# Will this change to a Trainium2 kernel pass its check?

The kernel runs 3 model parts in a row (bertl, olmo1, exaone) on the 8 cores of one Trainium2 chip. It is written with Tile and Bass and kept as a source tree under src/, which a build step joins into one file. The check builds it, runs it in the instruction-level simulator with the race detector on, and compares the outputs with a reference. The source before the change passes.

## The change

~~~diff
--- /dev/null
+++ b/src/common/first.py
@@ -0,0 +1,21 @@
+from concourse import mybir
+from concourse.replica_groups import get_cc_xor_peer_info
+from src.common.base import CORES
+def to_first(k, cc, i, recv, sends):
+    for arm in k.tc.SwitchCoreId([mybir.EngineType.Pool], n=128):
+        rank = arm.logical % CORES
+        if rank:
+            peer = get_cc_xor_peer_info(arm.logical, rank)
+            for dst, src in sends(rank):
+                cc.remote_dma(dst, src, remote_sem=cc.sems[i], pid=peer.peer_pid, routing_id=peer.peer_routing_id, dma_engine_mask=peer.peer_dma_mask)
+        else:
+            cc.wait_entry_barrier(synchronizes=[])
+            masks = [get_cc_xor_peer_info(arm.logical ^ r, r).peer_dma_mask for r in range(1, CORES)]
+            total = sum(mask.bit_count() * len(sends(r + 1)) for r, mask in enumerate(masks))
+            cc.wait_inc(cc.sems[i], total, acquire=[recv])
+class Stores:
+    def __init__(self, k):
+        self.k, self.pid = k, k.nc.sync.partition_id()
+    def put(self, out, src):
+        self.k.nc.sync.dma_start(out=out, in_=src, cond=self.pid == 0)
+
--- a/src/olmo1/plan.py
+++ b/src/olmo1/plan.py
@@ -31,6 +31,7 @@
             (f"o_ht{n}", (173 + i) * KB, (P, 512), BF, "o_out", "o_ffnA"),
             (f"o_hg{n}", (176 + 8 * i) * KB, (P, 8, 512), BF, "o_out", "o_ffnA" if n == "A" else "o_upB"),
             (f"o_st{n}", 205 * KB + 832 + 64 * i, (P, 12), F32, "o_out", "o_out"),
+            (f"o_all{n}", (51 + 8 * i) * KB, (P, 8, 512), BF, "e_out", "end"),
             (f"o_y1{n}", (164 + i) * KB, (P, 512), BF, "o_close" + n, "end"),
         ]
     for i in range(2):
--- a/src/schedule.py
+++ b/src/schedule.py
@@ -3,7 +3,8 @@
 from src.bertl.config import GROUPS
 from src.common import consts
 from src.common.base import BF
-from src.common.exchange import gather, gather_dram, meeting, scatter
+from src.common.exchange import gather, meeting, scatter
+from src.common.first import Stores, to_first
 from src.exaone import attend as e_attend, close as e_close, ffn as e_ffn, keys as e_keys, loads as e_loads, out as e_out
 from src.exaone import plan as e_plan, qkv as e_qkv
 from src.olmo1 import attend as o_attend, close as o_close, enter as o_enter, ffn as o_ffn, fold as o_fold, loads as o_loads, out as o_out
@@ -14,6 +15,7 @@
     for table in (consts.table("start", "end"), b_plan.table(), o_plan.table(), e_plan.table()):
         arena.place(table, LIFE)
 def run(k):
+    k.stores = Stores(k)
     bertl(k)
     olmo1(k)
     group_b(k)
@@ -59,10 +61,10 @@
     t = k.t
     o_loads.gate_up(k, gate=k.pe[0])
     o_qkv.run(k)
-    y0 = [k.nc.dram_tensor(f"y0{n}", [8, 128, w], BF) for n, w in (("A", 512), ("B", 256))]
-    with meeting(k, y0) as m:
+    y0 = {n: k.nc.dram_tensor(f"y0{n}", [8, 128, g.width], BF) for n, g in GROUPS}
+    with meeting(k, list(y0.values()), "first") as m:
         for i, n in enumerate("AB"):
-            gather_dram(m, i, y0[i][:, :, :], t[f"b_y0{n}"][:])
+            to_first(k, m, i, y0[n][:, :, :], lambda r: [(y0[n][r, :, :], t[f"b_y0{n}"][:])])
     o_loads.gain(k)
     o_attend.run(k)
     with meeting(k, [t["o_got0"], t["o_got1"]]) as m:
@@ -77,22 +79,29 @@
     e_loads.attention(k)
     e_loads.past(k, "v")
     o_ffn.gate_up(k, "A", 0, 8)
-    for buf, first, i, w in ((y0[0], 256, 64, 512), (y0[1], 0, 32, 256)):
-        for q in range(1024 // w):
-            k.nc.sync.dma_start(out=k.outs[0][first : first + 8 * i, q * w : (q + 1) * w].rearrange("(r i) c -> r i c", i=i), in_=buf[:, q * i : (q + 1) * i, :])
+    for n, g in GROUPS:
+        store_y0(k, g, 256 if n == "A" else 0, t[f"b_y0{n}"], y0[n])
     with meeting(k, [t["o_yg0"], t["o_yg1"]]) as m:
         for c in range(2):
             o_ffn.down(k, "A", 8 * c, 8 * c + 8)
             scatter(m, c, t[f"o_yg{c}"][:], t[f"o_yp{c}"][:])
+def store_y0(k, g, at, own, others):
+    for q in range(g.parts):
+        part, col = slice(q * g.tok, (q + 1) * g.tok), slice(q * g.width, (q + 1) * g.width)
+        k.stores.put(k.outs[0][at : at + g.tok, col], own[part, :])
+        rest = k.outs[0][at + g.tok : at + 8 * g.tok, col].rearrange("(r i) c -> r i c", i=g.tok)
+        k.stores.put(rest, others[1:8, part, :])
 def send_rows(k, n):
-    y1 = k.nc.dram_tensor(f"y1{n}", [8, 128, 512], BF)
-    with meeting(k, [y1]) as m:
-        gather_dram(m, 0, y1[:, :, :], k.t[f"o_y1{n}"][:])
-    return y1
-def store_rows(k, n, y1):
+    t = k.t
+    with meeting(k, [t[f"o_all{n}"]], "first") as m:
+        to_first(k, m, 0, t[f"o_all{n}"][:], lambda r: [(t[f"o_all{n}"][:, r, :], t[f"o_y1{n}"][:])])
+def store_rows(k, n):
+    t = k.t
     for q in range(4):
-        dst = k.outs[1][:, q * 512 : q * 512 + 512].rearrange("(r n i) c -> n r i c", n=2, i=32)
-        k.nc.sync.dma_start(out=dst["AB".index(n)], in_=y1[:, q * 32 : q * 32 + 32, :])
+        part = slice(32 * q, 32 * q + 32)
+        dst = k.outs[1][:, q * 512 : q * 512 + 512].rearrange("(r n i) c -> n i r c", n=2, i=32)["AB".index(n)]
+        k.stores.put(dst[:, 0, :], t[f"o_y1{n}"][part, :])
+        k.stores.put(dst[:, 1:8, :], t[f"o_all{n}"][part, 1:8, :])
 def group_b(k):
     t = k.t
     e_loads.small(k)
@@ -134,13 +143,13 @@
     with meeting(k, [t["o_yg1"]]) as m:
         o_ffn.down(k, "B", 14, 16)
         scatter(m, 0, t["o_yg1"][:], t["o_yp1"][:])
-    y1a = send_rows(k, "A")
+    send_rows(k, "A")
     e_out.total(k, "m", "e_parts1")
     e_out.add_norm(k, "m", 32)
     o_close.run(k, "B")
-    y1b = send_rows(k, "B")
+    send_rows(k, "B")
     e_close.run(k)
-    store_rows(k, "A", y1a)
-    k.nc.sync.dma_start(out=k.outs[2][:, :], in_=t["e_row"][:].rearrange("i h p c -> i (h p c)"))
-    store_rows(k, "B", y1b)
+    store_rows(k, "A")
+    k.stores.put(k.outs[2][:, :], t["e_row"][:].rearrange("i h p c -> i (h p c)"))
+    store_rows(k, "B")
 
~~~

## Review

The diff replaces gather_dram by to_first, sending y0 and y1 only to core 0, and adds o_all tiles from e_out to end. How do meeting, gather, gather_dram and scatter in src/common/exchange.py send, count and wait, and does meeting take a third argument such as "first"?

~~~text
$ cat -n src/common/exchange.py | sed -n '1,15p'
1	from contextlib import contextmanager
2	from src.common.base import GROUP
3	@contextmanager
4	def meeting(k, recvs, stream=None):
5	    with k.tc.collective(replica_groups=GROUP, shared_outs=[r[:] for r in recvs], sems=len(recvs), stream=stream) as cc:
6	        yield cc
7	def scatter(cc, i, recv, send):
8	    n = cc.remote_dma_broadcast_einops(recv, send, remote_sem=cc.sems[i], rearrange="R p S f -> S p R f")
9	    cc.wait_inc(cc.sems[i], n, acquire=[recv])
10	def gather(cc, i, recv, send):
11	    n = cc.remote_dma_broadcast_einops(recv, send, remote_sem=cc.sems[i], repeat="R p f -> S p R f")
12	    cc.wait_inc(cc.sems[i], n, acquire=[recv])
13	def gather_dram(cc, i, recv, send):
14	    n = cc.remote_dma_broadcast_einops(recv, send, remote_sem=cc.sems[i], repeat="R p f -> S R p f")
15	    cc.wait_inc(cc.sems[i], n, acquire=[recv])
~~~

In which order do the meetings, sends and stores run in the first part of src/schedule.py, and what are the phase names around e_out and end?

~~~text
$ cat -n src/schedule.py | sed -n '1,80p'
1	from src.bertl import attend as b_attend, close as b_close, ffn as b_ffn, flip as b_flip, loads as b_loads, out as b_out
2	from src.bertl import plan as b_plan
3	from src.bertl.config import GROUPS
4	from src.common import consts
5	from src.common.base import BF
6	from src.common.exchange import gather, gather_dram, meeting, scatter
7	from src.exaone import attend as e_attend, close as e_close, ffn as e_ffn, keys as e_keys, loads as e_loads, out as e_out
8	from src.exaone import plan as e_plan, qkv as e_qkv
9	from src.olmo1 import attend as o_attend, close as o_close, enter as o_enter, ffn as o_ffn, fold as o_fold, loads as o_loads, out as o_out
10	from src.olmo1 import plan as o_plan, qkv as o_qkv, tables as o_tables
11	LIFE = ["start", "b_flip", "b_qkv", "b_attend", "b_out", "e_keys", "b_up", "b_down", "b_close", "o_enter", "o_qkv", "o_attend", "o_out"]
12	LIFE += ["o_ffnA", "o_closeA", "e_qkv", "e_attend", "e_flip", "e_mix", "o_upB", "e_out", "e_norm", "e_ffn", "o_downB", "o_closeB", "e_close", "end"]
13	def place(k, arena):
14	    for table in (consts.table("start", "end"), b_plan.table(), o_plan.table(), e_plan.table()):
15	        arena.place(table, LIFE)
16	def run(k):
17	    bertl(k)
18	    olmo1(k)
19	    group_b(k)
20	def bertl(k):
21	    t = k.t
22	    b_loads.first(k)
23	    consts.make(k.nc, t)
24	    b_loads.vectors(k)
25	    o_loads.first(k)
26	    b_loads.second(k)
27	    o_loads.projections(k)
28	    e_loads.past(k, "k")
29	    b_flip.run(k)
30	    o_tables.run(k)
31	    b_attend.run(k)
32	    with meeting(k, [t["b_got"]]) as m:
33	        scatter(m, 0, t["b_got"][:], t["b_mix"][:])
34	    o_fold.run(k, "q")
35	    b_out.project(k)
36	    with meeting(k, [t["b_xgA"], t["b_xgB"]]) as m:
37	        for i, (n, g) in enumerate(GROUPS):
38	            b_out.norm(k, n, g)
39	            gather(m, i, t[f"b_xg{n}"][:], t[f"b_x1t{n}"][:])
40	    e_keys.run(k)
41	    o_fold.run(k, "k")
42	    o_fold.run(k, "v")
43	    o_loads.output(k, 0, 16, gate=k.pe[0])
44	    b_ffn.up(k, "A")
45	    with meeting(k, [t[f"b_yg{i}"] for i in range(3)]) as m:
46	        for i in range(2):
47	            b_ffn.down(k, "A", 4 * i, 4 * i + 4, t[f"b_yp{i}"])
48	            scatter(m, i, t[f"b_yg{i}"][:], t[f"b_yp{i}"][:])
49	        b_ffn.up(k, "B")
50	        b_ffn.down(k, "B", 0, 8, t["b_yp2"])
51	        scatter(m, 2, t["b_yg2"][:], t["b_yp2"][:])
52	    b_close.run(k, "A", ["b_yg0", "b_yg1"])
53	    with meeting(k, [t["o_ng"]]) as m:
54	        o_enter.run(k)
55	        gather(m, 0, t["o_ng"][:], t["o_nt"][:])
56	    b_close.run(k, "B", ["b_yg2"])
57	    o_enter.residual(k)
58	def olmo1(k):
59	    t = k.t
60	    o_loads.gate_up(k, gate=k.pe[0])
61	    o_qkv.run(k)
62	    y0 = [k.nc.dram_tensor(f"y0{n}", [8, 128, w], BF) for n, w in (("A", 512), ("B", 256))]
63	    with meeting(k, y0) as m:
64	        for i, n in enumerate("AB"):
65	            gather_dram(m, i, y0[i][:, :, :], t[f"b_y0{n}"][:])
66	    o_loads.gain(k)
67	    o_attend.run(k)
68	    with meeting(k, [t["o_got0"], t["o_got1"]]) as m:
69	        for h in range(2):
70	            scatter(m, h, t[f"o_got{h}"][:], t[f"o_mix{h}"][:])
71	    o_out.project(k)
72	    with meeting(k, [t["o_hgA"], t["o_hgB"]]) as m:
73	        for i, n in enumerate("AB"):
74	            o_out.norm(k, n)
75	            gather(m, i, t[f"o_hg{n}"][:], t[f"o_ht{n}"][:])
76	    o_loads.down(k, gate=k.pe[0])
77	    e_loads.attention(k)
78	    e_loads.past(k, "v")
79	    o_ffn.gate_up(k, "A", 0, 8)
80	    for buf, first, i, w in ((y0[0], 256, 64, 512), (y0[1], 0, 32, 256)):
~~~

The read of src/common/exchange.py showed that meeting takes a stream argument and that each wait_inc uses a count returned by the broadcast. Hazards to open: wrong total, stream mixing, shared bytes of o_all, and cond on the store. Where does the library define these calls?

~~~text
$ grep -rnE 'def (collective|remote_dma|remote_dma_broadcast_einops|wait_inc|wait_entry_barrier|SwitchCoreId|get_cc_xor_peer_info|partition_id|dma_start)\b' lib/concourse
(library or docs, not printed)
~~~

The diff places o_allA at 51 KB and o_allB at 59 KB, from e_out to end, in src/olmo1/plan.py. Which other tiles does this table place near those bytes, and during which phases?

~~~text
$ cat -n src/olmo1/plan.py | sed -n '1,38p'
1	from src.common.arena import KB
2	from src.common.base import BF, F32, P
3	def wo_life(i):
4	    return "b_qkv" if i < 3 else "b_out" if i < 12 else "b_up"
5	def table():
6	    rows = [(f"o_raw{n}", at * KB, (P, 16, 256), BF, "start", "b_up") for n, at in zip("qkv", (19, 27, 85))]
7	    rows += [("o_wf", 163 * KB, (P, 8, 768), BF, "b_out", "o_qkv"), ("o_fold", 175 * KB, (P, 4, 256), F32, "b_out", "b_up")]
8	    rows += [(f"o_cs{i}", (179 + i) * KB, (P, 4, P), BF, "start", "b_flip") for i in range(2)]
9	    rows += [("vecs", 181 * KB, (48, P), BF, "start", "b_flip"), ("cols", 205 * KB + 512, (P, 48), F32, "b_flip", "end")]
10	    rows += [("o_cst", 193 * KB, (P, 2, 512), BF, "b_flip", "o_qkv")]
11	    rows += [("o_n0", 96 * KB, (P, 512), BF, "b_close", "o_enter"), ("o_nt", 97 * KB, (P, 512), BF, "b_close", "o_enter")]
12	    rows += [("o_ng", 175 * KB, (P, 8, 512), BF, "o_enter", "o_qkv")]
13	    rows += [("o_rope", 183 * KB, (P, 4, 512), BF, "o_qkv", "o_qkv")]
14	    rows += [(f"o_{n}{h}", (187 + 2 * h + i) * KB, (P, 512), BF, "o_qkv", "o_attend") for h in range(2) for i, n in enumerate("qk")]
15	    rows += [("o_v", 191 * KB, (P, 4, 256), BF, "o_qkv", "o_attend")]
16	    rows += [("o_p", 183 * KB, (P, 4, 512), BF, "o_attend", "o_attend"), ("o_pT", 195 * KB, (P, 3, 512), BF, "o_attend", "o_attend")]
17	    rows += [(f"o_mix{h}", (198 + h) * KB, (P, 8, 64), BF, "o_attend", "o_out") for h in range(2)]
18	    rows += [(f"o_got{h}", (200 + h) * KB, (P, 8, 64), BF, "o_attend", "o_out") for h in range(2)]
19	    rows += [("o_sm", 205 * KB + 704, (P, 4, 4), F32, "o_attend", "o_attend"), ("o_st0", 205 * KB + 768, (P, 12), F32, "b_close", "o_enter")]
20	    rows += [(f"o_wo{i}", (99 + 4 * i) * KB, (P, 2048), BF, wo_life(i), "o_out") for i in range(16)]
21	    rows += [(f"o_wg{i}", (35 + 4 * i) * KB, (P, 2, 1024), BF, "o_qkv", "o_upB") for i in range(8)]
22	    rows += [(f"o_wu{i}", (67 + 4 * i) * KB, (P, 2, 1024), BF, "o_qkv", "o_upB") for i in range(8)]
23	    rows += [(f"o_wd{j}", (99 + 4 * j) * KB, (P, 2048), BF, "o_ffnA", "o_downB") for j in range(8)]
24	    rows += [("o_gm", 175 * KB, (P, 512), BF, "o_attend", "o_out"), ("o_hid", 131 * KB, (P, 8, 256), BF, "o_ffnA", "o_downB")]
25	    rows += [("o_sg", 163 * KB, (P, 2, 256), BF, "o_ffnA", "o_upB")]
26	    for i, n in enumerate("AB"):
27	        rows += [
28	            (f"o_yd{n}", (202 + i) * KB, (P, 512), BF, "o_enter", "o_out"),
29	            (f"o_x1{n}", (167 + 2 * i) * KB, (P, 512), F32, "o_out", "o_close" + n),
30	            (f"o_h2{n}", (171 + i) * KB, (P, 512), BF, "o_out", "o_out"),
31	            (f"o_ht{n}", (173 + i) * KB, (P, 512), BF, "o_out", "o_ffnA"),
32	            (f"o_hg{n}", (176 + 8 * i) * KB, (P, 8, 512), BF, "o_out", "o_ffnA" if n == "A" else "o_upB"),
33	            (f"o_st{n}", 205 * KB + 832 + 64 * i, (P, 12), F32, "o_out", "o_out"),
34	            (f"o_y1{n}", (164 + i) * KB, (P, 512), BF, "o_close" + n, "end"),
35	        ]
36	    for i in range(2):
37	        rows += [(f"o_yp{i}", (135 + 4 * i) * KB, (P, 8, 256), BF, "o_ffnA", "o_closeB"), (f"o_yg{i}", (143 + 4 * i) * KB, (P, 8, 256), BF, "o_ffnA", "o_closeB")]
38	    return rows
~~~

The lines of src/schedule.py give the phase list LIFE and the placement of four tables. Which exaone tiles does src/exaone/plan.py place between 51 KB and 67 KB in the phases from e_out to end?

~~~text
$ cat -n src/exaone/plan.py | sed -n '1,24p'
1	from src.common.arena import KB
2	from src.common.base import BF, F32, P
3	def table():
4	    rows = [(f"e_kp{i}", (69 + 4 * i) * KB, (P, 4, 8, 64), BF, "start", "e_keys") for i in range(4)]
5	    rows += [(f"e_kT{i}", (3 + 4 * i) * KB, (P, 4, 512), BF, "e_keys", "e_attend") for i in range(4)]
6	    rows += [(f"e_vp{i}", (19 + 4 * i) * KB, (P, 4, 8, 64), BF, "b_down", "e_mix") for i in range(4)]
7	    rows += [("e_w", 151 * KB, (P, 16, 384), BF, "o_ffnA", "e_qkv"), ("e_wo", 192 * KB, (P, 2, 2048), BF, "o_ffnA", "e_out")]
8	    rows += [("e_wg", 3 * KB, (P, 16, 512), BF, "e_flip", "e_ffn"), ("e_wu", 19 * KB, (P, 16, 512), BF, "o_upB", "e_ffn")]
9	    rows += [("e_wd", 35 * KB, (P, 4, 2048), BF, "e_out", "e_close"), ("e_row", 67 * KB, (16, 2, P, 8), BF, "e_close", "e_close")]
10	    rows += [("e_xs", 166 * KB, (P, 256), BF, "o_closeA", "e_qkv"), ("e_xg", 176 * KB, (P, 8, 256), BF, "o_closeA", "e_qkv")]
11	    rows += [("e_gqk", 171 * KB, (16, 5, 64), BF, "o_closeA", "e_qkv"), ("e_cs", 171 * KB + 640, (16, 2, 32), BF, "o_closeA", "e_qkv")]
12	    rows += [("e_q", 180 * KB, (16, 5, 64), F32, "e_qkv", "e_qkv"), ("e_sq", 181 * KB + 256, (16, 5, 64), F32, "e_qkv", "e_qkv")]
13	    rows += [("e_qd", 182 * KB + 512, (16, 5, 2, 64), BF, "e_qkv", "e_attend"), ("e_rs", 166 * KB + 512, (16, 8), F32, "e_qkv", "e_qkv")]
14	    rows += [("e_vn", 166 * KB + 544, (16, 64), BF, "e_qkv", "e_mix"), ("e_qT", 205 * KB, (P, 5, 16), BF, "e_attend", "e_attend")]
15	    rows += [("e_qb", 200 * KB, (P, 16, 16, 4), BF, "e_attend", "e_attend"), ("e_p", 202 * KB, (64, 2, 4, P), BF, "e_attend", "e_flip")]
16	    rows += [("e_pT", 204 * KB, (P, 8, 64), BF, "e_flip", "e_mix"), ("e_sm", 166 * KB + 672, (64, 8), F32, "e_attend", "e_attend")]
17	    rows += [("e_pnm", 166 * KB + 704, (64, 16), BF, "e_attend", "e_flip"), ("e_pn", 166 * KB + 736, (16, 64), BF, "e_flip", "e_mix")]
18	    rows += [("e_mT", 166 * KB + 864, (P, 2, 16), BF, "e_mix", "e_out")]
19	    rows += [("e_x1", 172 * KB, (P, 256), F32, "e_qkv", "e_close"), ("e_x1h", 173 * KB, (P, 256), BF, "e_norm", "e_close")]
20	    rows += [("e_part", 173 * KB + 512, (P, 256), BF, "e_out", "e_close"), ("e_sq2", 174 * KB, (P, 256), F32, "e_out", "e_close")]
21	    rows += [("e_t", 175 * KB, (P, 256), F32, "e_out", "e_close"), ("e_ss", 205 * KB + 160, (P, 2, 16), F32, "e_out", "e_close")]
22	    rows += [("e_parts0", 176 * KB, (P, 8, 256), BF, "e_out", "e_norm"), ("e_parts1", 180 * KB, (P, 8, 256), BF, "e_ffn", "e_close")]
23	    rows += [("e_sg", 171 * KB + 768, (P, 4, 16), BF, "e_ffn", "e_ffn"), ("e_hid", 171 * KB + 896, (P, 4, 16), BF, "e_ffn", "e_ffn")]
24	    return rows
~~~

o_wg4 to o_wg7 lie at 51 to 67 KB until o_upB and e_wd ends at 51 KB, as far as these two plans show. The grep in lib/ pointed to lib/concourse/tile.py line 2266 for collective. How does it build the entry barrier and allocate semaphores, and what does its stream argument change for the order against other collectives?

~~~text
$ cat -n lib/concourse/tile.py | sed -n '2266,2345p'
(library or docs, not printed)
~~~

The grep in lib/ pointed to lib/concourse/replica_groups.py line 551 for get_cc_xor_peer_info. Which XOR distances, and what mask and routing id, does it return for arm.logical, and is the mask the one whose bits the receiver counts?

~~~text
$ cat -n lib/concourse/replica_groups.py | sed -n '545,620p'
(library or docs, not printed)
~~~

The read of collective reached tile.py line 2324 for _collective_alloc, whose opening speaks of a ring of slots and of barrier semaphores per stream. How does it order a new entry against earlier collectives, their slots and the shared tiles?

~~~text
$ cat -n lib/concourse/tile.py | sed -n '2345,2424p'
(library or docs, not printed)
~~~

The docstring of _collective_alloc asks for alternate_barrier_sems where the transfers of a body leave some cores of a group untied to others; y1A and y1B in stream "first" send to core 0 alone. Which waits does the ready signal take, and would a core that announces no arrivals be held before the signal for y1B?

~~~text
$ cat -n lib/concourse/tile.py | sed -n '2424,2503p'
(library or docs, not printed)
~~~

tile.py 2424 to 2491 gives the first signal slots to wait for and the shared tiles. Which meetings does the whole of src/ open, and do the exaone and olmo1 code between the two y1 sends open another?

~~~text
$ grep -rnE 'meeting\(|collective\(|send_rows|remote_|barrier' src
src/schedule.py:32:    with meeting(k, [t["b_got"]]) as m:
src/schedule.py:36:    with meeting(k, [t["b_xgA"], t["b_xgB"]]) as m:
src/schedule.py:45:    with meeting(k, [t[f"b_yg{i}"] for i in range(3)]) as m:
src/schedule.py:53:    with meeting(k, [t["o_ng"]]) as m:
src/schedule.py:63:    with meeting(k, y0) as m:
src/schedule.py:68:    with meeting(k, [t["o_got0"], t["o_got1"]]) as m:
src/schedule.py:72:    with meeting(k, [t["o_hgA"], t["o_hgB"]]) as m:
src/schedule.py:83:    with meeting(k, [t["o_yg0"], t["o_yg1"]]) as m:
src/schedule.py:87:def send_rows(k, n):
src/schedule.py:89:    with meeting(k, [y1]) as m:
src/schedule.py:101:    with meeting(k, [t["e_xg"]], "e") as m:
src/schedule.py:118:    with meeting(k, [t["e_parts0"]], "e") as m:
src/schedule.py:121:    with meeting(k, [t["o_yg0"]]) as m:
src/schedule.py:131:    with meeting(k, [t["e_parts1"]], "e") as m:
src/schedule.py:134:    with meeting(k, [t["o_yg1"]]) as m:
src/schedule.py:137:    y1a = send_rows(k, "A")
src/schedule.py:141:    y1b = send_rows(k, "B")
src/common/exchange.py:4:def meeting(k, recvs, stream=None):
src/common/exchange.py:5:    with k.tc.collective(replica_groups=GROUP, shared_outs=[r[:] for r in recvs], sems=len(recvs), stream=stream) as cc:
src/common/exchange.py:8:    n = cc.remote_dma_broadcast_einops(recv, send, remote_sem=cc.sems[i], rearrange="R p S f -> S p R f")
src/common/exchange.py:11:    n = cc.remote_dma_broadcast_einops(recv, send, remote_sem=cc.sems[i], repeat="R p f -> S p R f")
src/common/exchange.py:14:    n = cc.remote_dma_broadcast_einops(recv, send, remote_sem=cc.sems[i], repeat="R p f -> S R p f")
~~~

The grep lists the meetings of the whole source: between send_rows at 137 and 141 there is none, so no meeting there ties all cores. Does lib/ say that the simulator detects a signal counted by an earlier barrier wait?

~~~text
$ grep -rnE 'semaphore race|SemaphoreRace|sem_race|alternate_barrier_sems=|race.*(monotonic|semaphore)|sim_assert_convergent' lib/concourse
(library or docs, not printed)
~~~

Bytes are closed for o_all as far as the olmo1 and exaone plans show. Does the check stop on the barrier semaphores of stream "first"?

## Verdict

1. The change sends y0 and y1 to rank 0 alone, in stream "first", and stores on pid 0.
2. Memory: o_allA and o_allB take 51 to 67 KB from e_out. o_wg4 to o_wg7 end at o_upB, e_wd ends at 51 KB, and e_row starts at 67 KB. Closed, as far as these two plans show.
3. Arrivals: rank 0 counts the bits of each sender's own mask (replica_groups.py line 563), waits at the entry barrier and acquires the receive buffer. The cond on the sync queue and unwritten outputs on other cores stay open.
4. Before, each gather announced arrivals on every core. Now a core other than 0 announces none in these bodies.
5. The docstring of _collective_alloc asks for alternate_barrier_sems in such a case; exchange.py line 5 does not pass it. Between y0 and y1A default-stream meetings tie the cores. Between y1A and y1B no meeting stands (schedule.py lines 137 to 141), and the ready signal (lines 2482 to 2491) waits for announced slots and shared tiles.
6. A fast core's y1B signal can thus meet a slow core's y1A barrier wait on the same semaphore. This weighs most: a semaphore race.

Forecast: semaphore race.

## The check

~~~text
tile_stack_bertl_olmo1_exaone.py: 38 modules, 1478 lines
E   concourse.bass_interp.WorkerRaceCondition: Worker process crashed during simulation: 1 (exit code 1), 2 (exit code 1), 3 (exit code 1), 4 (exit code 1), 5 (exit code 1), 6 (exit code 1), 7 (exit code 1), 8 (exit code 1)
E   Worker 1 raised bass_rust.SemaphoreRace: core 5 (I-4788) increments semaphore 254:monotonic_254 from 32 to 34 and is ordered neither after Pool (I-6817)'s wait for it >= 32 nor after core 3 (I-4472) (incremented it to 18), core 5 (I-4472) (incremented it to 20), core 4 (I-4472) (incremented it to 22), core 2 (I-4472) (incremented it to 24), core 7 (I-4472) (incremented it to 26), core 6 (I-4472) (incremented it to 28), core 1 (I-4472) (incremented it to 30), core 0 (I-4472) (incremented it to 32), which that wait counted: on hardware it may land first and be what that wait saw instead.
E   (The other workers' errors are in this exception's `raised`, and on stderr.)
1 failed
~~~

## Finding the cause

The check did stop on semaphore monotonic_254: core 5's increment from 32 to 34 is not ordered after the Pool wait for 32 that the message names. tile.py lines 2363 to 2369 describe two barrier sets taken in turn for bodies that leave cores untied. Does passing alternate_barrier_sems for stream "first" let the check pass?

Eight increments of 2, by I-4472 on the eight cores, take semaphore monotonic_254 from 16 to 32, which one Pool wait expects; core 5's I-4788 then adds 2 and is not ordered after that wait. The steps of 16 agree with the second and third entries on one barrier, likely y1A and y1B after y0. The change opens these in stream "first" through send_rows, and to_first sends to rank 0 alone, so a core with another rank announces no arrivals there. It may then signal the entry of y1B while a slower core still waits at the entry of y1A. src/common/exchange.py line 5 gives both entries the same semaphore. The old gather_dram tied every core to every peer.

~~~diff
--- a/src/common/exchange.py
+++ b/src/common/exchange.py
@@ -2,7 +2,7 @@
 from src.common.base import GROUP
 @contextmanager
 def meeting(k, recvs, stream=None):
-    with k.tc.collective(replica_groups=GROUP, shared_outs=[r[:] for r in recvs], sems=len(recvs), stream=stream) as cc:
+    with k.tc.collective(replica_groups=GROUP, shared_outs=[r[:] for r in recvs], sems=len(recvs), stream=stream, alternate_barrier_sems=stream == "first") as cc:
         yield cc
 def scatter(cc, i, recv, send):
     n = cc.remote_dma_broadcast_einops(recv, send, remote_sem=cc.sems[i], rearrange="R p S f -> S p R f")
~~~

The check likely passes. y0 and y1B likely take one barrier set and y1A the other, so the y1B signal no longer raises the semaphore that y1A waits on. The meetings between y0 and y1A order the y1B signal after the y0 waits. A hazard hidden by the first error remains possible.

~~~text
tile_stack_bertl_olmo1_exaone.py: 38 modules, 1478 lines
Relative error of output 0 in the simulator: 4.859e-03
Relative error of output 1 in the simulator: 7.566e-03
Relative error of output 2 in the simulator: 1.094e-02
1 passed
~~~

## Why

`send_rows` now opens the meetings for `o_allA` and `o_allB` in stream "first", and `to_first` sends to rank 0 alone, so a core of another rank announces no arrivals there. No other meeting stands between the two. The SemaphoreRace names monotonic_254: core 5's increment from 32 to 34 is not ordered after Pool's wait for 32. The message names no tile; the counts fit the entry of `o_allB` against the wait of `o_allA`. With `alternate_barrier_sems` set for stream "first" in src/common/exchange.py, as the one edit, the check passed; no run isolates the missing meeting between the two entries.

Consecutive entries on one stream's barrier failed here where the earlier body sent to rank 0 alone and no other meeting came between, and held where bodies exchanged among all cores or entries alternated barrier semaphores.

Read before the verdict: src/common/exchange.py:1-15, src/schedule.py:1-80, src/olmo1/plan.py:1-38, src/exaone/plan.py:1-24, lib/concourse/tile.py:2266-2345, lib/concourse/replica_groups.py:545-620, lib/concourse/tile.py:2345-2424, lib/concourse/tile.py:2424-2503.
